# Will this change to a Trainium2 kernel pass its check?

The kernel runs 3 model parts in a row (persimmon, moonl, qwen317) on the 8 cores of one Trainium2 chip. It is written with Tile and Bass and kept as a source tree under src/, which a build step joins into one file. The check builds it, runs it in the instruction-level simulator with the race detector on, and compares the outputs with a reference. The source before the change passes.

## The change

~~~diff
--- a/src/common/stream.py
+++ b/src/common/stream.py
@@ -1,21 +1,26 @@
-from src.common import order
+from concourse import mybir
 from src.common.types import P
+RING = 10
+_SYNC = mybir.DependencyInfo(mybir.DependencyClass.Sync, mybir.DependencyReason.DATA)
 class Stream:
     def __init__(self, ctx):
-        self.ctx, self.behind = ctx, None
+        self.ctx, self.behind, self.count = ctx, None, 0
+        self.ring = [ctx.tc.alloc_semaphore(f"stream_{n}") for n in range(RING)]
     def hold(self, wait):
         self.behind = wait
-    def load(self, out, in_):
-        dma = self.ctx.nc.sync.dma_start(out=out, in_=in_)
+    def load(self, tile, *pieces):
+        tc, sem = self.ctx.tc, self.ring[self.count % RING]
+        self.count += 1
+        with tc.tile_critical(name=f"load_{self.count}", done={(sem, 16 * len(pieces)): [tile]}) as section:
+            for out, in_ in pieces:
+                self.ctx.nc.sync.dma_start(out=out, in_=in_).then_inc(sem, 16)
         if self.behind is not None:
-            order.after(self.ctx, dma, self.behind, "the exchange has the DMA engines")
-        return dma
-    def rows(self, tile, weight, step=None, order="(p k) c -> p k c"):
-        view = weight.rearrange(order, p=P)
-        count = view.shape[1]
-        for k in range(0, count, step or count):
-            last = min(k + (step or count), count)
-            self.load(tile[:, k:last, :], view[:, k:last, :])
+            tc.add_manual_dep(section, self.behind.ins.name, _SYNC, reason="the exchange has the DMA engines")
+    def rows(self, tile, weight, step=None, order="(p k) c -> p k c", view=None):
+        source, view = weight.rearrange(order, p=P), tile if view is None else view
+        count = source.shape[1]
+        step = step or count
+        self.load(tile, *((view[:, k : k + step, :], source[:, k : k + step, :]) for k in range(0, count, step)))
 def small(ctx, out, in_, queue="scalar"):
     return getattr(ctx.nc, queue).dma_start(out=out, in_=in_)
 
--- a/src/moonl/loads.py
+++ b/src/moonl/loads.py
@@ -1,16 +1,17 @@
 import concourse.bass as bass
 from src.common import evac
 from src.common.arena import Banks
+from src.common.stream import small
 from src.common.types import BF, F32, OWN, P
 from src.moonl import config as c
 def q(ctx, plan):
     plan.w_kv = ctx.tile("m_w_kv", [P, c.KT, c.LAT + c.ROT], BF)
     plan.w_q = ctx.tile("m_w_q", [P, c.KT, c.HEADS, c.HEAD_Q], BF)
     ctx.stream.rows(plan.w_kv, ctx.ins["moonl_w_kv"])
-    ctx.stream.rows(plan.w_q.rearrange("p k h e -> p k (h e)"), ctx.ins["moonl_w_q"], 4)
+    ctx.stream.rows(plan.w_q, ctx.ins["moonl_w_q"], 4, view=plan.w_q.rearrange("p k h e -> p k (h e)"))
 def lift(ctx, plan):
     plan.w_lift = ctx.tile("m_w_lift", [P, c.LT, c.HEADS, 256], BF)
-    ctx.stream.rows(plan.w_lift.rearrange("p k h e -> p k (h e)"), ctx.ins["moonl_w_lift"], order="(k p) c -> p k c")
+    ctx.stream.rows(plan.w_lift, ctx.ins["moonl_w_lift"], order="(k p) c -> p k c", view=plan.w_lift.rearrange("p k h e -> p k (h e)"))
 def o(ctx, plan, a):
     tile = ctx.tile("m_w_o", [P, c.KT, 512], BF)
     ctx.stream.rows(tile, ctx.ins["moonl_w_o"][:, 512 * a : 512 * a + 512], order="(k p) c -> p k c")
@@ -18,8 +19,8 @@
 def mlp(ctx, plan):
     plan.w_gu = ctx.tile("m_w_gu", [P, 2, c.KT, c.MY_HIDDEN], BF)
     plan.w_down = ctx.tile("m_w_down", [P, c.HT, c.WIDTH], BF)
-    for n, name in enumerate(("gate", "up")):
-        ctx.stream.load(plan.w_gu[:, n], ctx.ins[f"moonl_w_{name}"].rearrange("(p k) c -> p k c", p=P))
+    ctx.stream.load(plan.w_gu, *((plan.w_gu[:, n], ctx.ins[f"moonl_w_{name}"].rearrange("(p k) c -> p k c", p=P))
+                                 for n, name in enumerate(("gate", "up"))))
     ctx.stream.rows(plan.w_down, ctx.ins["moonl_w_down"], order="(k p) c -> p k c")
 def tables(ctx, plan):
     nc, n = ctx.nc, c.MY_TOKENS
@@ -28,8 +29,8 @@
     plan.own, pid = ctx.tile("own", [P, c.PAIRS, OWN], BF), nc.sync.partition_id()
     for i in range(c.TILES):
         for k, name in enumerate(("cos", "sin")):
-            ctx.stream.load(cs[OWN * i : OWN * i + OWN, k, :], ctx.ins[f"moonl_{name}"][bass.ds(pid * OWN + 128 * i, OWN), :])
-    ctx.stream.load(own16[:], ctx.const.ident[:, bass.ds(pid * OWN, OWN)])
+            small(ctx, cs[OWN * i : OWN * i + OWN, k, :], ctx.ins[f"moonl_{name}"][bass.ds(pid * OWN + 128 * i, OWN), :], "sync")
+    small(ctx, own16[:], ctx.const.ident[:, bass.ds(pid * OWN, OWN)], "sync")
     nc.vector.tensor_copy(plan.own[:], own16[:].unsqueeze(1).broadcast_to([P, c.PAIRS, OWN]))
     for table, factor in ((plan.turn_k, 1.0), (plan.turn_q, c.SCALE)):
         for half in range(2):
--- a/src/persimmon/loads.py
+++ b/src/persimmon/loads.py
@@ -5,18 +5,15 @@
 def x(ctx, plan, tiles):
     for i in tiles:
         plan.xs[i] = ctx.tile("x", [P, c.WIDTH], BF)
-        ctx.stream.load(plan.xs[i][:], ctx.ins["persimmon_x"][128 * i : 128 * i + 128, :])
+        ctx.stream.load(plan.xs[i], (plan.xs[i][:], ctx.ins["persimmon_x"][128 * i : 128 * i + 128, :]))
 def own_rows(ctx, plan):
     pid = ctx.nc.scalar.partition_id()
     plan.x = ctx.tile("x_own", [c.MY_TOKENS, c.WIDTH], BF)
     for i in range(c.TILES):
         small(ctx, plan.x[OWN * i : OWN * i + OWN, :], ctx.ins["persimmon_x"][bass.ds(pid * OWN + 128 * i, OWN), :])
-def qkv(ctx, plan, names):
-    if "q" in names:
-        plan.w_in = ctx.tile("w_qkv_in", [P, 3, c.KT, c.MY_COLS], BF)
-    for name in names:
-        view = ctx.ins[f"persimmon_w_{name}"].rearrange("(p k) c -> p k c", p=P)
-        ctx.stream.load(plan.w_in[:, "qkv".index(name)], view)
+def qkv(ctx, plan):
+    w = plan.w_in = ctx.tile("w_qkv_in", [P, 3, c.KT, c.MY_COLS], BF)
+    ctx.stream.load(w, *((w[:, n], ctx.ins[f"persimmon_w_{name}"].rearrange("(p k) c -> p k c", p=P)) for n, name in enumerate("qkv")))
 def biases(ctx, plan):
     plan.rows = ctx.tile("rows", [96, c.WIDTH], BF)
     plan.b_qkv = ctx.tile("b_qkv", [1, 3, c.MY_COLS], BF)
--- a/src/qwen317/loads.py
+++ b/src/qwen317/loads.py
@@ -7,18 +7,17 @@
 def weights(ctx, plan):
     plan.w_qkv = ctx.tile("q_w_qkv", [P, c.KT, 512], BF)
     plan.w_o = ctx.tile("q_w_o", [P, c.HEADS_A_KEY, c.WIDTH], BF)
-    for name, lo, hi in (("q", 0, 256), ("k", 256, 384), ("v", 384, 512)):
-        ctx.stream.load(plan.w_qkv[:, :, lo:hi], ctx.ins[f"qwen317_w_{name}"].rearrange("(p k) c -> p k c", p=P))
+    ctx.stream.load(plan.w_qkv, *((plan.w_qkv[:, :, lo:hi], ctx.ins[f"qwen317_w_{name}"].rearrange("(p k) c -> p k c", p=P))
+                                  for name, lo, hi in (("q", 0, 256), ("k", 256, 384), ("v", 384, 512))))
     ctx.stream.rows(plan.w_o, ctx.ins["qwen317_w_o"], order="(k p) c -> p k c")
 def cache(ctx, name):
     return ctx.ins[f"qwen317_{name}_past"].rearrange("b h (p s) e -> p b (h s) e", s=c.ST)
 def values(ctx, plan):
     plan.v_past = ctx.tile("v_past", [P, c.BATCH, c.ST, c.HEAD], BF)
-    for half in range(2):
-        ctx.stream.load(plan.v_past[:, 8 * half : 8 * half + 8], cache(ctx, "v")[:, 8 * half : 8 * half + 8])
+    ctx.stream.load(plan.v_past, *((plan.v_past[:, b : b + 8], cache(ctx, "v")[:, b : b + 8]) for b in (0, 8)))
 def keys(ctx, quarter):
     k_past = ctx.tile("k_past", [P, 4, c.ST, c.HEAD], BF)
-    ctx.stream.load(k_past[:], cache(ctx, "k")[:, 4 * quarter : 4 * quarter + 4])
+    ctx.stream.load(k_past, (k_past[:], cache(ctx, "k")[:, 4 * quarter : 4 * quarter + 4]))
     return k_past
 def turn_keys(ctx, plan, quarter, k_past, ring):
     if quarter == 0:
@@ -41,7 +40,7 @@
         where(plan.of_batch[:, :, 16 * d : 16 * d + 16], [[1, 16], [-1, 16]], 0, 0)
     g.memset(plan.source[:], 0.0)
     pid, rows = ctx.nc.sync.partition_id(), slice(OWN * c.SOURCE, OWN * c.SOURCE + OWN)
-    ctx.stream.load(plan.source[64:80, :OWN], ctx.const.ident[rows, bass.ds(pid * OWN, OWN)])
+    small(ctx, plan.source[64:80, :OWN], ctx.const.ident[rows, bass.ds(pid * OWN, OWN)], "sync")
     g.memset(plan.own_row[:], 0.0)
     by_four = plan.own_row[:].rearrange("p (d e f) -> p d e f", d=2, f=4)
     for n in range(c.GROUPS):
--- a/src/schedule.py
+++ b/src/schedule.py
@@ -19,7 +19,7 @@
 from src.qwen317.plan import Plan as Qwen
 def persimmon(ctx, plan, after):
     loads.x(ctx, plan, (0,))
-    loads.qkv(ctx, plan, "qkv")
+    loads.qkv(ctx, plan)
     loads.x(ctx, plan, (1, 2, 3, 4, 5))
     ctx.const.first(ctx)
     heads.load_tables(ctx, plan)
~~~

## Review

The change replaces per-DMA loads with critical sections that count on ten semaphores reused in a ring. Which lines of src/ call the stream, the hold, alloc_semaphore or tile_critical?

~~~text
$ grep -rnE 'stream|alloc_semaphore|tile_critical|loads\.|add_manual_dep|\.hold\(' src
src/qwen317/loads.py:4:from src.common.stream import small
src/qwen317/loads.py:11:        ctx.stream.load(plan.w_qkv[:, :, lo:hi], ctx.ins[f"qwen317_w_{name}"].rearrange("(p k) c -> p k c", p=P))
src/qwen317/loads.py:12:    ctx.stream.rows(plan.w_o, ctx.ins["qwen317_w_o"], order="(k p) c -> p k c")
src/qwen317/loads.py:18:        ctx.stream.load(plan.v_past[:, 8 * half : 8 * half + 8], cache(ctx, "v")[:, 8 * half : 8 * half + 8])
src/qwen317/loads.py:21:    ctx.stream.load(k_past[:], cache(ctx, "k")[:, 4 * quarter : 4 * quarter + 4])
src/qwen317/loads.py:44:    ctx.stream.load(plan.source[64:80, :OWN], ctx.const.ident[rows, bass.ds(pid * OWN, OWN)])
src/moonl/loads.py:9:    ctx.stream.rows(plan.w_kv, ctx.ins["moonl_w_kv"])
src/moonl/loads.py:10:    ctx.stream.rows(plan.w_q.rearrange("p k h e -> p k (h e)"), ctx.ins["moonl_w_q"], 4)
src/moonl/loads.py:13:    ctx.stream.rows(plan.w_lift.rearrange("p k h e -> p k (h e)"), ctx.ins["moonl_w_lift"], order="(k p) c -> p k c")
src/moonl/loads.py:16:    ctx.stream.rows(tile, ctx.ins["moonl_w_o"][:, 512 * a : 512 * a + 512], order="(k p) c -> p k c")
src/moonl/loads.py:22:        ctx.stream.load(plan.w_gu[:, n], ctx.ins[f"moonl_w_{name}"].rearrange("(p k) c -> p k c", p=P))
src/moonl/loads.py:23:    ctx.stream.rows(plan.w_down, ctx.ins["moonl_w_down"], order="(k p) c -> p k c")
src/moonl/loads.py:31:            ctx.stream.load(cs[OWN * i : OWN * i + OWN, k, :], ctx.ins[f"moonl_{name}"][bass.ds(pid * OWN + 128 * i, OWN), :])
src/moonl/loads.py:32:    ctx.stream.load(own16[:], ctx.const.ident[:, bass.ds(pid * OWN, OWN)])
src/schedule.py:21:    loads.x(ctx, plan, (0,))
src/schedule.py:22:    loads.qkv(ctx, plan, "qkv")
src/schedule.py:23:    loads.x(ctx, plan, (1, 2, 3, 4, 5))
src/schedule.py:26:    loads.own_rows(ctx, plan)
src/schedule.py:27:    loads.biases(ctx, plan)
src/schedule.py:30:    loads.up(ctx, plan)
src/schedule.py:31:    loads.down(ctx, plan)
src/schedule.py:32:    m_loads.tables(ctx, after)
src/schedule.py:36:    ctx.stream.hold(plan.hg_arrived)
src/schedule.py:37:    m_loads.q(ctx, after)
src/schedule.py:39:    m_loads.lift(ctx, after)
src/schedule.py:43:        ctx.stream.hold(before.sent[a])
src/schedule.py:44:        m_loads.o(ctx, plan, a - 1)
src/schedule.py:46:        m_loads.turn_lift(ctx, plan)
src/schedule.py:58:    ctx.stream.hold(plan.lat_arrived)
src/schedule.py:59:    keys = [q_loads.keys(ctx, quarter) for quarter in range(4)]
src/schedule.py:60:    m_loads.mlp(ctx, plan)
src/schedule.py:61:    q_loads.weights(ctx, after)
src/schedule.py:68:        q_loads.turn_keys(ctx, after, quarter, keys[quarter], ring)
src/schedule.py:69:    ctx.stream.hold(plan.hg_arrived)
src/schedule.py:70:    q_loads.values(ctx, after)
src/schedule.py:71:    q_loads.masks(ctx, after)
src/schedule.py:72:    q_loads.tables(ctx, after)
src/schedule.py:74:    q_loads.gain(ctx, after, plan.hg_arrived)
src/common/ctx.py:3:from src.common.stream import Stream
src/common/ctx.py:8:        self.mem, self.stream, self.flip = Arena(tc), Stream(self), 0
(58 lines in all)
~~~

The printed grep shows src/persimmon/loads.py was cut from the output. Which loads of src/persimmon/loads.py use the stream and with what arguments?

~~~text
$ cat -n src/persimmon/loads.py | sed -n '1,60p'
1	import concourse.bass as bass
2	from src.common.stream import small
3	from src.common.types import BF, OWN, P
4	from src.persimmon import config as c
5	def x(ctx, plan, tiles):
6	    for i in tiles:
7	        plan.xs[i] = ctx.tile("x", [P, c.WIDTH], BF)
8	        ctx.stream.load(plan.xs[i][:], ctx.ins["persimmon_x"][128 * i : 128 * i + 128, :])
9	def own_rows(ctx, plan):
10	    pid = ctx.nc.scalar.partition_id()
11	    plan.x = ctx.tile("x_own", [c.MY_TOKENS, c.WIDTH], BF)
12	    for i in range(c.TILES):
13	        small(ctx, plan.x[OWN * i : OWN * i + OWN, :], ctx.ins["persimmon_x"][bass.ds(pid * OWN + 128 * i, OWN), :])
14	def qkv(ctx, plan, names):
15	    if "q" in names:
16	        plan.w_in = ctx.tile("w_qkv_in", [P, 3, c.KT, c.MY_COLS], BF)
17	    for name in names:
18	        view = ctx.ins[f"persimmon_w_{name}"].rearrange("(p k) c -> p k c", p=P)
19	        ctx.stream.load(plan.w_in[:, "qkv".index(name)], view)
20	def biases(ctx, plan):
21	    plan.rows = ctx.tile("rows", [96, c.WIDTH], BF)
22	    plan.b_qkv = ctx.tile("b_qkv", [1, 3, c.MY_COLS], BF)
23	    for n, name in enumerate("qkv"):
24	        small(ctx, plan.b_qkv[:, n, :], ctx.ins[f"persimmon_b_{name}"].unsqueeze(0), "gpsimd")
25	    small(ctx, plan.rows[32:33, :], ctx.ins["persimmon_b_o"].unsqueeze(0), "gpsimd")
26	    small(ctx, plan.rows[64:65, :], ctx.ins["persimmon_b_down"].unsqueeze(0), "gpsimd")
27	def columns(ctx, weight, name, shape, count, order):
28	    tiles = []
29	    for a in range(count):
30	        tile, width = ctx.tile(name, shape, BF), shape[-1]
31	        ctx.stream.rows(tile, ctx.ins[weight][:, width * a : width * a + width], order=order)
32	        tiles.append(tile)
33	    return tiles
34	def o(ctx, plan):
35	    plan.w_o = columns(ctx, "persimmon_w_o", "w_o", [P, c.KT, 512], 4, "(k p) c -> p k c")
36	def up(ctx, plan):
37	    plan.w_up = columns(ctx, "persimmon_w_up", "w_up", [P, c.KT, 512], 2, "(p k) c -> p k c")
38	def down(ctx, plan):
39	    plan.w_down = columns(ctx, "persimmon_w_down", "w_down", [P, c.HT, 512], 4, "(k p) c -> p k c")
~~~

src/persimmon/loads.py shows one stream load a tile in x, and columns() gives one rows() a tile for o, up and down. In lib/concourse, where are tile_critical, its done argument and alloc_semaphore defined?

~~~text
$ grep -rnE 'tile_critical|def alloc_semaphore|\bdone\b|def add_manual_dep|critical_done' lib/concourse
(library or docs, not printed)
~~~

Which pages of docs/ speak of tile_critical, of critical sections or of alloc_semaphore?

~~~text
$ grep -rnE 'tile_critical|alloc_semaphore|critical section|add_manual_dep' docs
(library or docs, not printed)
~~~

The grep pointed to lines 118 to 179 of docs/trainium-docs/programming-models/02-tile.md. What do these lines demand of a section with done, of its semaphore across reuse, and of the wait for the values?

~~~text
$ cat -n docs/trainium-docs/programming-models/02-tile.md | sed -n '114,182p'
(library or docs, not printed)
~~~

The grep in lib/concourse pointed to lines 673 to 734 of lib/concourse/tile_rust.pyi. May a section be the waiting side of add_manual_dep?

~~~text
$ cat -n lib/concourse/tile_rust.pyi | sed -n '660,738p'
(library or docs, not printed)
~~~

The documentation says that in a done section Tile adds waits on earlier work per accessed tensor, that done lists whole tiles, and that Tile holds later code back until the listed value is reached if that code depends on what the body does with the listed tile. It also says that this core's increments on a listed semaphore come only after the section before on that semaphore has reached its count. A section may be given a Sync dependency on earlier work. How does src/common/arena.py place the tiles?

~~~text
$ cat -n src/common/arena.py | sed -n '1,80p'
1	from contextlib import ExitStack
2	from src.common.places import PLACES, SBUF_KB
3	KB = 1024
4	BANK = 2 * KB
5	SIZE = {"bfloat16": 2, "float32": 4}
6	class Arena:
7	    def __init__(self, tc):
8	        self.stack, self.count, self.turns = ExitStack(), 0, {}
9	        self.sb = self.stack.enter_context(tc.sbuf_pool(name="arena", bufs=1))
10	        self.ps = self.stack.enter_context(tc.psum_pool(name="banks", bufs=1))
11	    def _tag(self, name):
12	        self.count += 1
13	        return f"{name}_{self.count}"
14	    def tile(self, name, shape, dtype):
15	        size, *slots = PLACES[name]
16	        turn = self.turns[name] = self.turns.get(name, -1) + 1
17	        offset, need = int(slots[turn % len(slots)] * KB), SIZE[dtype.name]
18	        for n in shape[1:]:
19	            need *= n
20	        assert need <= size * KB and offset + need <= SBUF_KB * KB and offset % 32 == 0, (name, need, size, offset)
21	        return self.sb.tile(shape, dtype, name=name, tag=self._tag(name), offset=offset)
22	    def bank(self, name, shape, dtype, bank):
23	        return self.ps.tile(shape, dtype, name=name, tag=self._tag(name), offset=bank * BANK)
24	    def close(self):
25	        self.stack.close()
26	class Banks:
27	    def __init__(self, ctx, name, banks):
28	        self.mem, self.name, self.banks, self.turn = ctx.mem, name, list(banks), 0
29	    def next(self, shape, dtype):
30	        bank = self.banks[self.turn % len(self.banks)]
31	        self.turn += 1
32	        return self.mem.bank(self.name, shape, dtype, bank)
~~~

The old load used order.after on the wait held in behind. What kind of dependency did src/common/order.py add?

~~~text
$ cat -n src/common/order.py | sed -n '1,60p'
1	from concourse import mybir
2	_SYNC = mybir.DependencyInfo(mybir.DependencyClass.Sync, mybir.DependencyReason.DATA)
3	_NOSYNC = mybir.DependencyInfo(mybir.DependencyClass.NoSync, mybir.DependencyReason.SCHED_ONLY)
4	def behind(ctx, later, earlier, reason):
5	    ctx.tc.add_manual_dep(later.ins, earlier.ins.name, _NOSYNC, reason=reason)
6	def after(ctx, later, earlier, reason):
7	    ctx.tc.add_manual_dep(later.ins, earlier.ins.name, _SYNC, reason=reason)
~~~

src/common/arena.py reads PLACES. Which offsets and how many slots does each streamed tile have in src/common/places.py, and which tiles share those bytes?

~~~text
$ cat -n src/common/places.py | sed -n '1,80p'
1	SBUF_KB = 207.5
2	W, A = 16.5, 145.0
3	def _const(byte, size):
4	    return (size / 1024, byte / 1024)
5	CONST = {
6	    "ident": _const(0, 256), "mask": _const(256, 256), "ones": _const(512, 256), "pick": _const(768, 32),
7	    "vec": _const(800, 480), "eps": (32 / 1024, 1280 / 1024, 1312 / 1024), "own16": _const(1344, 32), "own": _const(1376, 192),
8	    "source": _const(9248, 64), "vec_rows": _const(1632, 256), "vec_raw": _const(1888, 256), "pick_i": _const(2848, 1152),
9	    "stats": (160 / 1024, *((2144 + 160 * i) / 1024 for i in range(4))),
10	    "rows": _const(4000, 4096),
11	    "x_own": _const(8096, 4096),
12	    "q_raw": _const(8096, 1024), "own_row": _const(9120, 64), "head": _const(9184, 32), "head_block": _const(9216, 32),
13	    "table": _const(12192, 3072), "swing": _const(15264, 1536),
14	    "m_turn_k": _const(12192, 512), "m_turn_q": _const(12704, 512), "m_cs": _const(13216, 256),
15	    "q_table": _const(13472, 2048), "of_batch": _const(15520, 1024),
16	}
17	PERSIMMON = {
18	    "w_qkv_in": (24, W + 24), "w_qkv": (24, W),
19	    "w_o": (16, *(W + 24 + 16 * a for a in range(4))),
20	    "w_up": (16, *(W + 88.5 + 16 * m for m in range(2))),
21	    "w_down": (8, W, W + 8, W + 16, W + 120.5),
22	    "h": (24, A), "b_qkv": (1.5, A + 59.5), "bias": (1.5, W + 124.5), "moments": (1 / 32, A + 56.5), "first_moments": (1 / 32, A + 56.625), "all_moments": (1 / 16, A + 56.75), "b_col": (1, A + 57),
23	    "x": (4, *(W + 88.5 + 4 * i for i in range(6))), "n1": (4, *(W + 112.5 + 4 * i for i in range(3))),
24	    "qT": (6, A + 24), "kT": (3, A + 30), "v": (3, A + 33), "sq": (2, A + 36), "qn": (2, A + 38, A + 40), "turned": (1, A + 42, A + 43),
25	    "tmp": (2, A + 44), "p": (1.5, A + 47, A + 48.5, A + 50), "pT": (1.5, A + 51.5, A + 53, A + 54.5),
26	    "one": (1 / 32, *(A + 56 + i / 32 for i in range(16))), "mix_out": (3, A + 56.5), "mix_in": (3, A + 59.5),
27	    "cs": (0.5, A + 46), "gains": (0.5, A + 46.5),
28	    "x1": (8, A + 24), "n2": (4, A + 32), "h2": (3, A + 36), "h2_all": (24, A),
29	    "hid": (12, A + 39), "relu": (1.5, A + 51, A + 52.5, A + 54), "y0": (4, A + 51),
30	    "part": (6, A + 56, A + 32), "arrived": (6, *(A + 6 * a for a in range(4))),
31	}
32	MOONL = {
33	    "m_w_q": (54, W + 24), "m_w_kv": (10.5, W + 78),
34	    "m_w_lift": (18, W + 88.5), "m_w_kT": (9, W + 106.5),
35	    "m_w_o": (12, W, W + 12, A + 39),
36	    "m_w_gu": (24, W + 24), "m_w_down": (12, W + 48),
37	    "m_n1": (3, W + 115.5), "m_h": (2, W + 118.5), "m_lat_own": (1, W + 120.5), "m_lat": (5, A), "m_latT": (5, A + 5),
38	    "m_qT": (2, A + 10), "m_rot": (1.5, A + 12), "m_t1": (3, A + 13.5), "m_t2": (3, W + 121.5), "m_rotT": (1, W + 124.5),
39	    "m_qL": (5.75, A + 32), "m_p": (1.25, A + 56, A + 57.25, A + 58.5), "m_pT": (2, A + 18, A + 20), "m_mixL": (5.75, A + 24),
40	    "m_mixT": (2, A + 30), "m_one": (1 / 32, *(A + 55 + i / 32 for i in range(16))), "m_sq": (1, A + 38),
41	    "m_x3": (6, A + 32), "m_n3": (3, A + 39), "m_h3": (2, A + 42), "m_h3_all": (15, W + 88.5),
42	    "m_hid": (5, A + 44), "m_th": (1.25, A + 10, A + 11.25), "m_gate": (1.25, A + 12.5, A + 13.75),
43	    "m_part": (3, A + 55, A + 58), "m_arrived": (3, A, A + 3, A + 6, A + 16, A + 19), "m_y1": (3, W + 116),
44	}
45	QWEN = {
46	    "k_past": (4, W + 106.5, W + 110.5, W + 84, A + 10), "v_past": (16, W),
47	    "q_kT": (8, W + 16, A + 24), "q_w_qkv": (16, W + 60), "q_w_o": (8, W + 76),
48	    "q_sums": (1 / 32, A + 61), "q_sq": (1, A + 22.5), "q_n": (4, W + 119), "q_hT_own": (0.5, W + 123), "q_hT": (4, W + 24),
49	    "q_h": (4, W + 31), "q_part": (1, W + 35), "q_arrived": (8, W + 36), "q_y2": (1, W + 44), "q_one": (0.125, W + 45),
50	    "q_qk": (1, W + 45.125), "q_u": (1, W + 46.125), "q_t": (1, W + 47.125), "q_sq2": (1, W + 48.125), "q_qkv": (0.75, W + 49.125),
51	    "q_qm": (1, W + 50), "q_p": (1, W + 51), "q_pT": (1, W + 52), "q_dot": (0.5, W + 53), "q_fresh": (0.0625, W + 53.5),
52	    "q_mix": (0.125, W + 53.625),
53	}
54	PLACES = CONST | PERSIMMON | MOONL | QWEN
~~~

The new rows() slices from k to k + step without min(), and the step of w_q is 4. What is WIDTH, and so KT for the step of 4?

~~~text
$ cat -n src/moonl/config.py | sed -n '1,24p'
1	from src.common.types import CORES, OWN
2	TOKENS, WIDTH, HEADS, NOPE, ROT, LAT, HIDDEN = 640, 1536, 12, 128, 64, 384, 4096
3	HEAD_Q = NOPE + ROT
4	EPS = 1e-6
5	SCALE = 0.093819419
6	TILES = TOKENS // 128
7	KT = WIDTH // 128
8	LT = LAT // 128
9	PAIRS = HEADS // 2
10	MY_TOKENS = TILES * OWN
11	ROWS = PAIRS * OWN
12	MY_HIDDEN = HIDDEN // CORES
13	HT = MY_HIDDEN // 128
14	EIGHT = ("core_a", "core_b", "hbm")
15	SHARDS = {"moonl_w_gate": (None, EIGHT), "moonl_w_up": (None, EIGHT), "moonl_w_down": (EIGHT, None)}
~~~

KT is 1536 // 128, which is 12, so step 4 never passes the axis. Does another place of src/ free or clear semaphores?

~~~text
$ grep -rnE 'free_semaphores|sem_clear|barrier|TileContext|Ctx\(|= .*stream\.(load|rows)|then_inc|For_i|\.If\(|reuse_waits|loads\.(x|o|up|qkv)\(' src
src/main.py:9:    ctx = Ctx(tc, ins, outs)
src/schedule.py:21:    loads.x(ctx, plan, (0,))
src/schedule.py:22:    loads.qkv(ctx, plan, "qkv")
src/schedule.py:23:    loads.x(ctx, plan, (1, 2, 3, 4, 5))
src/schedule.py:30:    loads.up(ctx, plan)
src/schedule.py:44:        m_loads.o(ctx, plan, a - 1)
src/common/exchange.py:41:                cc.wait_entry_barrier(synchronizes=[whole])
src/persimmon/attention.py:57:        loads.o(ctx, plan)
~~~

In the printed lines no semaphore is freed or cleared. Does loads.o at line 57 of src/persimmon/attention.py run inside a manual schedule?

~~~text
$ cat -n src/persimmon/attention.py | sed -n '28,80p'
28	    nc.vector.memset(plan.qT[:], 0.0)
29	    plan.v = ctx.tile("v", [P, c.TILES, c.MY_COLS], BF)
30	    plan.send = ctx.tile("mix_out", [P, CORES, c.PAIRS, c.TILES, 16], BF)
31	    plan.h = ctx.tile("h", [P, c.KT, c.TOKENS], BF)
32	    ps_qk, ps_v, ps_t, ps_m = (Banks(ctx, name, [bank]) for name, bank in (("qk", 0), ("v", 1), ("turn", 6), ("mix", 7)))
33	    one_bank, two_banks, ps_ln = Banks(ctx, "s", [2, 3, 4]), Banks(ctx, "s2", [2, 4]), Banks(ctx, "ln1", [5])
34	    early, waiting, turned_p, turned, normed = Banks(ctx, "ln1", [2, 3, 4, 5]), [], [], {}, {}
35	    def turn_next():
36	        i, h, p = waiting.pop(0)
37	        turned_p.append((i, h, turn_p(ctx, i, p, ps_t)))
38	    def mix_next():
39	        i, h, pT = turned_p.pop(0)
40	        if h % 2 == 0:
41	            plan.out = ps_m.next([P, P], F32)
42	        mix(ctx, plan, i, h, pT, plan.out)
43	        if h % 2:
44	            evac.copy(ctx, plan.send[:, :, h // 2, i, :], plan.out[:].rearrange("p (s j) -> p s j", j=16), on="dve")
45	    def after_quarter(project, n):
46	        if n == 1:
47	            turned[project.i] = heads.norm_and_turn(ctx, plan, project.i, project.qk)
48	        if n == 3:
49	            evac.copy(ctx, plan.v[:, project.i, :], project.v[:, 0, :], on="act")
50	    with ctx.tc.manual_schedule(engines={mybir.EngineType.PE}):
51	        normed[0] = ln1.rows(ctx, plan, 0)
52	        for half, on in enumerate(("act", "dve")):
53	            ln1.transpose(ctx, plan, 0, normed[0], half, early, on)
54	        ln1.share_moments(ctx, plan)
55	        order.behind(ctx, ctx.const.widen_first(), plan.own_moments, "DVE takes the moments ahead of the vectors")
56	        ctx.stream.hold(plan.moments_arrived)
57	        loads.o(ctx, plan)
58	        qkv.bias_rows(ctx, plan, Banks(ctx, "bias", [6, 7]))
59	        qkv.scale_weights(ctx, plan)
60	        for i in range(AHEAD):
61	            project = qkv.Project(ctx, plan, i, ps_qk, ps_v)
62	            for n in range(4):
63	                project.quarter(n)
64	                if i:
65	                    after_quarter(project, n)
66	            normed[i + 1] = ln1.rows(ctx, plan, i + 1)
67	            if i == 0:
68	                heads.tables(ctx, plan)
69	                for n in range(4):
70	                    after_quarter(project, n)
71	            for half, on in enumerate(("act", "dve")):
72	                ln1.transpose(ctx, plan, i + 1, normed[i + 1], half, early, on)
73	        normed[AHEAD + 1] = ln1.rows(ctx, plan, AHEAD + 1)
74	        for i in range(c.TILES):
75	            qkv.transpose(ctx, plan, i, turned[i], ps_t)
76	            project = qkv.Project(ctx, plan, i + AHEAD, ps_qk, ps_v) if i + AHEAD < c.TILES else None
77	            for h in range(c.MY_HEADS):
78	                n, ahead = 128 * (i + 1), i + AHEAD + 1
79	                s = scores(ctx, plan, i, h, one_bank if n <= 512 else two_banks)
80	                p, one = ctx.tile("p", [P, c.TOKENS], BF), ctx.tile("one", [P, 4], F32)
~~~

Line 57 of src/persimmon/attention.py loads w_o inside a manual schedule of PE alone, before scale_weights at line 59. Places puts the first w_o slots on the bytes of w_qkv_in, so that load must wait for readers traced later (likely those of scale_weights). Whether a section waits for such a release as a plain DMA does was not shown and stays open. Does the changed kernel pass the check?

## Verdict

1. The change puts each stream-loaded tile's loads into one tile_critical section with done on a ring of ten semaphores. Before, each DMA used Tile's shared completion semaphores.
2. Counts: each piece adds 16 and the listed value is 16 * len(pieces), so partial arrival cannot meet it. By 02-tile.md, values count from the entry (line 147), and an increment of this core on a listed semaphore comes only after the section before on it has reached its full count (line 157). That closes the reuse of a semaphore here, where the local DMAs of the sections make the increments.
3. Readers: whole tiles are listed, and Tile adds the wait for the value (line 153). Views are passed beside the tile.
4. Pieces: moonl KT is 1536 // 128 = 12, so the step of 4 never overruns without min().
5. Holds: Sync dependencies of a section are allowed, and it gets the same Sync dependency on the same wait, now for all its pieces. Only PE is in the manual schedule of attention.py line 50, so SP may be reordered.
6. The own16, m_cs and source loads become plain sync DMAs, ordered by Tile. They lose the hold, which for source was only about timing, likely.
7. Weighs most: w_o at W+24 takes the bytes of w_qkv_in while its readers are traced later. Slot release likely orders the section as it did the DMA. The ring adds a wait only on the section ten earlier, and no cycle was found. This rule for sections was not read and stays open.
8. Semaphore supply was not counted and is open. Outcome: passes, likely.

Forecast: passes.

## The check

~~~text
tile_stack_persimmon_moonl_qwen317.py: 42 modules, 1419 lines
Relative error of output 0 in the simulator: 3.826e-03
Relative error of output 1 in the simulator: 5.262e-03
Relative error of output 2 in the simulator: 5.652e-03
1 passed
~~~

## What the pass rests on

The check passed, with relative errors of 3.826e-03, 5.262e-03 and 5.652e-03. It does not settle which wait carries the safety. By line 153 of 02-tile.md, Tile makes later code wait for the listed value if that code depends on what the body does with the listed tile. Does the kernel fail when the tile is listed at 16 and the full count stands with no tile?

The value 16 * len(pieces), listed with the tile, makes each reader wait until all pieces of that tile have landed. The patch lists the tile at 16 and keeps the full count with no tile, so the section's total stays true. Readers of w_qkv_in, m_w_q, m_w_gu, q_w_qkv and v_past should then pass after 16 of 48 or 32 increments, which several unordered DMAs can supply in part. The race detector should report a semaphore race at such a wait.

~~~diff
--- a/src/common/stream.py
+++ b/src/common/stream.py
@@ -11,7 +11,7 @@
     def load(self, tile, *pieces):
         tc, sem = self.ctx.tc, self.ring[self.count % RING]
         self.count += 1
-        with tc.tile_critical(name=f"load_{self.count}", done={(sem, 16 * len(pieces)): [tile]}) as section:
+        with tc.tile_critical(name=f"load_{self.count}", done={(sem, 16 * len(pieces)): [], (sem, 16): [tile]}) as section:
             for out, in_ in pieces:
                 self.ctx.nc.sync.dma_start(out=out, in_=in_).then_inc(sem, 16)
         if self.behind is not None:
~~~

The build should pass and the simulator should stop with a SemaphoreRace on a stream semaphore, likely at the first use of w_qkv_in, whose section has three DMAs of 16 each.

~~~text
tile_stack_persimmon_moonl_qwen317.py: 42 modules, 1419 lines
E   concourse.bass_interp.WorkerFailure: Worker process crashed during simulation: 1 (exit code 1), 2 (exit code 1), 4 (exit code 1), 6 (exit code 1), 8 (exit code 1)
E   Worker 1 raised RuntimeError: Attempt to read data for sbuf tensor q_w_qkv_2640 (id: 227) accessed memory that's potentially conflicting with
E     - m_w_q_1544 (debug: Some(OpDebugInfo(OpDebugInfoData { op_name: None, tensorizer_id: None, filename: Some("tile_stack_persimmon_moonl_qwen317.py"), lineno: Some(79), bass_funcname: Some("common_arena__Arena.tile"), kernel_name: Some("test_tile_stack_persimmon_moonl_qwen317:timed_kernel"), 
E    [len(self.mem_ids) = 332]
E   caused by RuntimeError: in instruction I-3528: OpDebugInfo(OpDebugInfoData { op_name: None, tensorizer_id: None, filename: Some("tile_stack_persimmon_moonl_qwen317.py"), lineno: Some(1256), bass_funcname: Some("qwen317_loads__gain"), kernel_name: Some("test_tile_stack_persimmon_moonl_qwen317:timed_kernel"), 
E   (The other workers' errors are in this exception's `raised`, and on stderr.)
1 failed
~~~

## Why

In src/common/stream.py the changed kernel lists each loaded tile in done= at 16 * len(pieces), the sum of its pieces' increments of 16, and the check passed. With the tile listed at 16 and the full count with no tile, worker 1 failed in gain of src/qwen317/loads.py: its read of q_w_qkv, a tile loaded in three pieces, met bytes last written through m_w_q. The runs isolate neither the reuse of the ten semaphores nor the hold nor the slot release for w_o.

The verdict held, but the try's forecast slipped in naming a SemaphoreRace, likely at w_qkv_in; the reported error came from the check on reads, at q_w_qkv.

In these runs the kernel held where readers of a tile loaded in several pieces were ordered behind all of its pieces, and failed where the value listed with such a tile was only one piece's worth of increments.

Read before the verdict: src/persimmon/loads.py:1-60, docs/trainium-docs/programming-models/02-tile.md:114-182, lib/concourse/tile_rust.pyi:660-738, src/common/arena.py:1-80, src/common/order.py:1-60, src/common/places.py:1-80, src/moonl/config.py:1-24, src/persimmon/attention.py:28-80.
